# Will this change to a Trainium2 kernel pass its check?

The kernel runs 3 model parts in a row (qformer, siglip, santa) on the 8 cores of one Trainium2 chip. It is written with Tile and Bass and kept as a source tree under src/, which a build step joins into one file. The check builds it, runs it in the instruction-level simulator with the race detector on, and compares the outputs with a reference. The source before the change passes.

## The change

~~~diff
--- a/src/common/setup.py
+++ b/src/common/setup.py
@@ -14,9 +14,9 @@
         s.hand(k.warm.source, b)
         nc.vector.wait_ge(sem, 16)
         s.dve.did(nc.vector.tensor_copy(c.ident[:], c.id32[:]))
-        for t, (view, source) in zip(p.x_nat, qformer_load.tokens(k, p)):
+        for t, queue, (view, source) in zip(p.x_nat, (act, act, sp), qformer_load.tokens(k, p)):
             sem = take()
-            act.dma_start(out=view, in_=source).then_inc(sem, 16)
+            queue.dma_start(out=view, in_=source).then_inc(sem, 16)
             s.counted(sem, 16, t)
     k.act_pid = act.partition_id()
     for t, view, source in qformer_load.value_weights(k, p):
@@ -38,7 +38,6 @@
         for stack in (k.stack3, k.stack4):
             s.pool.settle()
             s.pool.did(nc.gpsimd.memset(stack.raw[:], 0.0))
-    qformer_load.memory(k, p, k.stream)
     qformer_load.norm_vectors(k, k.stack2)
     more_vectors(k, "vectors2", act, k.stack2)
 def more_vectors(k, name, queue, stack, extra=()):
--- a/src/common/stream.py
+++ b/src/common/stream.py
@@ -1,4 +1,4 @@
-SLOTS = 8
+SLOTS = 12
 RUN = 768
 def chunks(n, run=RUN):
     parts = -(-n // run)
--- a/src/qformer/cross_attention.py
+++ b/src/qformer/cross_attention.py
@@ -3,11 +3,12 @@
 from src.qformer import heads
 from src.qformer.config import SCALE
 from src.qformer.plan import CROSS
-def queries(k, s, p):
+def query_bias(k, s, p):
     a = p.b_cq.make(k, s, lambda j, i: p.w_cq[:, j, :], 6, "q_b_a", [(0, 1, 128, "q_b_cq", 0)], 2)
     for line in (s.dve, s.act, s.pool):
         line.wait(a)
     s.act.wait(heads.mask_bias(k, s, p, p.b_cq.col(0), 1))
+def queries(k, s, p):
     ps = k.arena.bank(3)[:, 0:256]
     a = s.pe.did(chain(k.nc, ps, [(p.w_cq[:, j, :], p.x[0].block(j)) for j in range(6)]))
     heads.queries(k, s, p, ps, a, lambda lo, hi: p.b_cq.col(0, lo, hi), 1)
--- a/src/qformer/layer.py
+++ b/src/qformer/layer.py
@@ -18,20 +18,22 @@
     with Section(k, "q_keys") as s:
         turned = memory.turn(k, s, p, range(1, 6))
         inputs.turn_own(k, s, p, 3, k.stack2.turn(k, s, 4))
-        memory.keys(k, s, p, 0, 2, turned)
+        memory.keys(k, s, p, 0, 6, turned)
         s.pe.wait(*turned.values())
     with Section(k, "q_out0") as s:
         ps, a = project(k, s, lambda c: p.w_o[:, c, :], lambda c: p.mix_got[0][:, c, :], 8, 6, 0)
         marks = []
-        fill = [lambda s: memory.keys(k, s, p, 2, 4), lambda s: memory.keys(k, s, p, 4, 7)]
-        fill += [lambda s: marks.append(memory.keys(k, s, p, 7, 11)), lambda s: memory.keys_out(k, s, p, 1, marks[0])]
+        fill = [lambda s: memory.keys(k, s, p, 6, 9), lambda s: memory.keys(k, s, p, 9, 12)]
+        fill += [lambda s: marks.append(memory.keys(k, s, p, 12, 22)), lambda s: memory.keys_out(k, s, p, 1, marks[0])]
         residual.close(k, s, p, ps, (a,), ("q_g_a", "q_b_a", None), fill)
         memory.keys_out(k, s, p, 0, marks[0])
     p.x[0].send(k)
     k.x.within_pair("k", p.kT, p.k_give)
 def cross_queries(k, p):
     with Section(k, "q_cross_q") as s:
-        memory.values(k, s, p)
+        memory.values(k, s, p, (0,))
+        cross_attention.query_bias(k, s, p)
+        memory.values(k, s, p, (1,))
         for give in p.v_give:
             s.hand(give, (s.act, s.act.n), (s.dve, s.dve.n))
         cross_attention.queries(k, s, p)
--- a/src/qformer/load.py
+++ b/src/qformer/load.py
@@ -31,15 +31,14 @@
 def value_weights(k, p):
     own = own_columns(k.act_pid)
     return [(p.w_v, p.w_v[:], blocks(k, "w_v")[:, :, own]), (p.row_v, p.row_v[:], k.ins["qformer_b_v"][own].unsqueeze(0))]
-def memory(k, p, st):
+def first(k, p, st):
+    x = k.ins["qformer_x"]
     src = k.ins["qformer_mem"].rearrange("(t p) f -> p t f", p=128)
     for t, cols in zip(p.mem_nat, (slice(0, 768), slice(768, 1408))):
-        st.load(t, (t[:], src[:, :, cols]), queue=k.nc.scalar)
-def first(k, p, st):
-    x = k.ins["qformer_x"]
-    st.load(p.w_ck, (p.w_ck[:], blocks(k, "w_ck")))
+        st.load(t, (t[:], src[:, :, cols]))
     st.load(p.x_own, (p.x_own[0:12, :], x[bass.ds(k.pid * 12, 12), :]), (p.x_own[12:32, :], x[bass.ds(k.pid * 20 + 96, 20), :]))
     out_weights(k, "w_o", p.w_o, st)
+    st.load(p.w_ck, (p.w_ck[:], blocks(k, "w_ck")))
 def cross(k, p, st):
     st.load(p.w_cv, (p.w_cv[:], blocks(k, "w_cv")))
     st.load(p.w_cq, (p.w_cq[:], blocks(k, "w_cq")[:, :, own_columns(k.pid)]))
--- a/src/qformer/memory.py
+++ b/src/qformer/memory.py
@@ -21,11 +21,11 @@
             s.hand(TURN[g % len(TURN)], freed[g])
     return freed
 def keys(k, s, p, lo, hi, turned={}):
-    for j in range(lo, hi):
-        if j % 2 == 0 and j // 2 in turned:
-            s.pe.wait(turned[j // 2])
-        for h in range(2):
-            ins = k.nc.tensor.matmul(k.arena.bank(KEYS[h]), lhsT=p.w_ck[:, j, 64 * h : 64 * h + 128], rhs=p.memT[:, j, :], start=j == 0, stop=j == 10)
+    for i in range(lo, hi):
+        j, h = divmod(i, 2)
+        if i % 4 == 0 and i // 4 in turned:
+            s.pe.wait(turned[i // 4])
+        ins = k.nc.tensor.matmul(k.arena.bank(KEYS[h]), lhsT=p.w_ck[:, j, 64 * h : 64 * h + 128], rhs=p.memT[:, j, :], start=j == 0, stop=j == 10)
     return s.pe.did(ins)
 def keys_out(k, s, p, h, ready):
     ps, bias, give = k.arena.bank(KEYS[h]), k.col(f"q_b_ck{h}"), p.k_give[h]
@@ -37,9 +37,10 @@
         a = line.did(k.nc.scalar.activation(give[:], ps, ACT.Identity, bias=bias))
     s.hand(KEYS[h], a)
     s.hand(give, a)
-def values(k, s, p):
+def values(k, s, p, banks):
     nc = k.nc
-    for b, bank in enumerate(VALUES):
+    for b in banks:
+        bank = VALUES[b]
         ps = k.arena.bank(bank)[:, 0:384].rearrange("p (t c) -> p t c", c=192)
         for t in range(2):
             at = 128 * (2 * b + t)
--- a/src/qformer/self_attention.py
+++ b/src/qformer/self_attention.py
@@ -31,11 +31,10 @@
     return keys, units, values, made
 def run(k, s, p, work, beside):
     keys, units, values, made = work
-    values(0)
     units = [(p.qz[:, u, :], p.kT_self[:], [keys, *units[u]]) for u in range(3)]
     groups = heads.whole(lambda t: p.v_self[:, t, :])
     nothing = lambda s: None
-    fill = [nothing, lambda s: values(1), nothing, nothing, beside]
+    fill = [nothing, lambda s: values(0), lambda s: values(1), nothing, beside]
     a = attend(k, s, units, 2, (groups, made), SCALE, SELF, k.attn.views(3, 2), heads.finish(k, s, p), fill)
     s.hand(p.mix_give, a)
 
~~~

## Review

The change alters several sections of src/qformer/layer.py. This read is to find out the whole order of sections, and which tiles each one hands on.

~~~text
$ cat -n src/qformer/layer.py | sed -n '1,80p'
1	from concourse import mybir
2	from src.common.ffn import down, up
3	from src.common.lines import Section
4	from src.common.out_proj import project
5	from src.common.warm import warm
6	from src.qformer import cross_attention, inputs, memory, residual, self_attention
7	from src.qformer.config import FF_BLOCKS
8	ALU = mybir.AluOpType
9	def self_half(k, p):
10	    with Section(k, "q_in") as s:
11	        warm(k, 5)
12	        inputs.turn_x(k, s, p)
13	    with Section(k, "q_self") as s:
14	        work = self_attention.project(k, s, p)
15	        self_attention.run(k, s, p, work, lambda s: memory.turn(k, s, p, range(0, 1)))
16	    k.x.scatter("mix0", p.mix_got[0][:], p.mix_give[:])
17	def first_out(k, p):
18	    with Section(k, "q_keys") as s:
19	        turned = memory.turn(k, s, p, range(1, 6))
20	        inputs.turn_own(k, s, p, 3, k.stack2.turn(k, s, 4))
21	        memory.keys(k, s, p, 0, 2, turned)
22	        s.pe.wait(*turned.values())
23	    with Section(k, "q_out0") as s:
24	        ps, a = project(k, s, lambda c: p.w_o[:, c, :], lambda c: p.mix_got[0][:, c, :], 8, 6, 0)
25	        marks = []
26	        fill = [lambda s: memory.keys(k, s, p, 2, 4), lambda s: memory.keys(k, s, p, 4, 7)]
27	        fill += [lambda s: marks.append(memory.keys(k, s, p, 7, 11)), lambda s: memory.keys_out(k, s, p, 1, marks[0])]
28	        residual.close(k, s, p, ps, (a,), ("q_g_a", "q_b_a", None), fill)
29	        memory.keys_out(k, s, p, 0, marks[0])
30	    p.x[0].send(k)
31	    k.x.within_pair("k", p.kT, p.k_give)
32	def cross_queries(k, p):
33	    with Section(k, "q_cross_q") as s:
34	        memory.values(k, s, p)
35	        for give in p.v_give:
36	            s.hand(give, (s.act, s.act.n), (s.dve, s.dve.n))
37	        cross_attention.queries(k, s, p)
38	        k.stack3.turn(k, s, 0)
39	        warm(k, 6)
40	    k.x.within_pair("v", p.v, p.v_give)
41	def cross_half(k, p):
42	    with Section(k, "q_cross") as s:
43	        s.act.touch(k.attn.pT, k.attn.recip)
44	        s.dve.touch(k.attn.diag, k.attn.maxes, p.mix_give)
45	        cross_attention.run(k, s, p)
46	        warm(k, 7)
47	    k.x.scatter("mix1", p.mix_got[1][:], p.mix_give[:])
48	def second_out(k, p):
49	    with Section(k, "q_out1") as s:
50	        s.dve.wait(p.b_co.make(k, s, lambda c, j: p.w_co[:, c, 128 * j : 128 * j + 128], 8, "q_b_cv", [(0, 6, 128, "q_b_co", 0)], 3))
51	        s.dve.did(k.nc.vector.tensor_tensor(p.xb[:], p.xb[:], p.b_co.wide(6, 32), ALU.add))
52	        s.dve.settle()
53	        ps, a = project(k, s, lambda c: p.w_co[:, c, :], lambda c: p.mix_got[1][:, c, :], 8, 6, 0)
54	        residual.close(k, s, p, ps, (a,), ("q_g_c", "q_b_c", "q_b_down"), [lambda s: warm(k, 2), lambda s: warm(k, 3)])
55	        p.b_up.make(k, s, lambda j, m: p.w_up[:, j, 128 * m : 128 * m + 128], 6, "q_b_c", [(0, 3, 128, "q_b_up", 0)], 4)
56	        warm(k, 18)
57	        k.nc.scalar.preload_act_table_set("gelu_apprx_tanh_and_others")
58	    p.x[1].send(k)
59	def ffn(k, p):
60	    with Section(k, "q_ffn") as s:
61	        marks = up(k, s, p.w_up, p.x[1], FF_BLOCKS, p.b_up.col, p.hid, (0, 1, 2))
62	        k.stack4.turn(k, s, 5)
63	        down(k, s, p.w_down, p.hid, marks, p.y, 0, FF_BLOCKS, (3, 4))
64	    p.y.send(k, 0)
65	    with Section(k, "q_down") as s:
66	        down(k, s, p.w_down, p.hid, [], p.y, 1, FF_BLOCKS, (6,))
67	        k.nc.scalar.preload_act_table_set("natural_log_exp_and_others")
68	        warm(k, 16)
69	    p.y.send(k, 1)
70	def close(k, s, p):
71	    s.dve.touch(k.norm.near, p.r, p.y0T)
72	    ps, a = p.y.fold(k, s, 0)
73	    fill = [lambda s: warm(k, 2), lambda s: warm(k, 3), lambda s: warm(k, 4)]
74	    return residual.close(k, s, p, ps, (a,), ("q_g_m", "q_b_m", None), fill, end=True)
~~~

The change splits memory.keys and memory.values by index. This read of src/qformer/memory.py is to find out the banks, the turn groups and the hand-overs before the change.

~~~text
$ cat -n src/qformer/memory.py | sed -n '1,80p'
1	from concourse import mybir
2	from src.common.matmul import chain
3	from src.common.turn import turn_blocks
4	from src.qformer.plan import KEYS, TURN, VALUES
5	ALU = mybir.AluOpType
6	ACT = mybir.ActivationFunctionType
7	def turn(k, s, p, groups):
8	    freed = {}
9	    for g in groups:
10	        lo, hi = 2 * g, min(2 * g + 2, 11)
11	        nat, first = (p.mem_nat[0], 0) if hi <= 6 else (p.mem_nat[1], 6)
12	        if g - len(TURN) in freed:
13	            s.pe.wait(freed[g - len(TURN)])
14	        views = [nat[:, t, 128 * (j - first) : 128 * (j - first) + 128] for j in range(lo, hi) for t in range(4)]
15	        ps, ins = turn_blocks(k, views, TURN[g % len(TURN)], 128)
16	        a = s.pe.did(ins)
17	        line, copy = (s.act, k.nc.scalar.copy) if g in (1, 3) else (s.dve, k.nc.vector.tensor_copy)
18	        line.wait(a)
19	        freed[g] = line.did(copy(p.memT[:, lo:hi, :].rearrange("p j (t r) -> p (j t) r", r=128), ps))
20	        if g + len(TURN) not in groups:
21	            s.hand(TURN[g % len(TURN)], freed[g])
22	    return freed
23	def keys(k, s, p, lo, hi, turned={}):
24	    for j in range(lo, hi):
25	        if j % 2 == 0 and j // 2 in turned:
26	            s.pe.wait(turned[j // 2])
27	        for h in range(2):
28	            ins = k.nc.tensor.matmul(k.arena.bank(KEYS[h]), lhsT=p.w_ck[:, j, 64 * h : 64 * h + 128], rhs=p.memT[:, j, :], start=j == 0, stop=j == 10)
29	    return s.pe.did(ins)
30	def keys_out(k, s, p, h, ready):
31	    ps, bias, give = k.arena.bank(KEYS[h]), k.col(f"q_b_ck{h}"), p.k_give[h]
32	    line = (s.act, s.dve)[h]
33	    line.wait(ready)
34	    if h:
35	        a = line.did(k.nc.vector.tensor_scalar(give[:], ps, bias, None, ALU.add))
36	    else:
37	        a = line.did(k.nc.scalar.activation(give[:], ps, ACT.Identity, bias=bias))
38	    s.hand(KEYS[h], a)
39	    s.hand(give, a)
40	def values(k, s, p):
41	    nc = k.nc
42	    for b, bank in enumerate(VALUES):
43	        ps = k.arena.bank(bank)[:, 0:384].rearrange("p (t c) -> p t c", c=192)
44	        for t in range(2):
45	            at = 128 * (2 * b + t)
46	            ins = chain(nc, ps[:, t, :], [(p.memT[:, j, at : at + 128], p.w_cv[:, j, :]) for j in range(11)])
47	        a = s.pe.did(ins)
48	        line, copy = (s.dve, nc.vector.tensor_copy) if b else (s.act, nc.scalar.copy)
49	        line.wait(a)
50	        for h in range(2):
51	            out = p.v_give[h][:, 256 * b : 256 * b + 256].rearrange("p (t c) -> p t c", c=128)
52	            a = line.did(copy(out, ps[:, :, 64 * h : 64 * h + 128]))
53	        s.hand(bank, a)
~~~

The change moves values(0) from ahead of attend into a fill step. This read of src/qformer/self_attention.py is to find out what values writes, in which bank, and who reads it.

~~~text
$ cat -n src/qformer/self_attention.py | sed -n '1,80p'
1	from concourse import mybir
2	from src.common.attend import attend
3	from src.common.matmul import chain
4	from src.qformer import heads
5	from src.qformer.config import SCALE
6	from src.qformer.plan import SELF
7	ALU = mybir.AluOpType
8	ACT = mybir.ActivationFunctionType
9	def project(k, s, p):
10	    nc, a, pe, act, ones = k.nc, k.arena, s.pe, s.act, k.consts.ones
11	    kps, qps = a.bank(3)[:, 0:256], a.bank(4)[:, 0:256]
12	    vps = a.bank(5)[:, 0:256].rearrange("p (t c) -> p t c", c=128)
13	    m = pe.did(chain(nc, kps, [(p.w_k[:, j, :], p.xT[:, j, :]) for j in range(6)]))
14	    n = pe.did(chain(nc, qps, [(p.w_q[:, j, :], p.xT[:, j, :]) for j in range(6)]))
15	    turned = k.stack.turn(k, s, 6)
16	    s.hand(6, turned)
17	    for line in (act, s.dve, s.pool):
18	        line.wait(turned)
19	    act.wait(m)
20	    keys = act.did(nc.scalar.activation(p.kT_self[:], kps, ACT.Identity, bias=k.col("q_b_k")))
21	    act.wait(heads.mask_bias(k, s, p, k.col("q_b_q"), 0))
22	    m = n
23	    units = heads.queries(k, s, p, qps, m, lambda lo, hi: k.col("q_b_q", parts=hi - lo, start=lo), 0)
24	    made = []
25	    def values(t):
26	        chain(nc, vps[:, t, :], [(p.xT[:, j, 128 * t : 128 * t + 128], p.w_v[:, j, :]) for j in range(6)], stop=False)
27	        m = pe.did(nc.tensor.matmul(vps[:, t, :], lhsT=ones[0:1, :], rhs=p.row_v[:], start=False, stop=True))
28	        if t:
29	            act.wait(m)
30	            made.append(act.did(nc.scalar.copy(p.v_self[:], vps)))
31	    return keys, units, values, made
32	def run(k, s, p, work, beside):
33	    keys, units, values, made = work
34	    values(0)
35	    units = [(p.qz[:, u, :], p.kT_self[:], [keys, *units[u]]) for u in range(3)]
36	    groups = heads.whole(lambda t: p.v_self[:, t, :])
37	    nothing = lambda s: None
38	    fill = [nothing, lambda s: values(1), nothing, nothing, beside]
39	    a = attend(k, s, units, 2, (groups, made), SCALE, SELF, k.attn.views(3, 2), heads.finish(k, s, p), fill)
40	    s.hand(p.mix_give, a)
~~~

values(1) appends its mark to the made list in a fill step, and keys uses KEYS banks. Open hazards: PSUM banks shared, made read too early. Which banks does src/qformer/plan.py give?

~~~text
$ cat -n src/qformer/plan.py | sed -n '1,80p'
1	from src.common.arena import BF, F32
2	from src.common.attend import Rings
3	from src.common.carry import Carried
4	from src.common.halves import Gathered, Scattered
5	SELF = Rings(rows=(0, 1), shifted=(2, 3), sums=(5,), outputs=(4,))
6	CROSS = Rings(rows=(0, 1), shifted=(2, 3), sums=(5,), outputs=(4, 6))
7	TURN = (7, 0, 1, 2)
8	KEYS, VALUES = (6, 5), (4, 1)
9	CUTS = (0, 6)
10	class Plan:
11	    def __init__(self, m):
12	        p = m.early.put
13	        self.w_q, self.w_k, self.w_v, self.w_cq = (p(n, [128, 6, 128], BF) for n in ("w_q", "w_k", "w_v", "w_cq"))
14	        self.x_nat = [p("x_nat0", [96, 768], BF), p("x_nat1", [80, 768], BF), p("x_nat2", [80, 768], BF)]
15	        self.x_own = p("x_own", [32, 768], BF)
16	        self.mem_nat = [p("mem_nat0", [128, 4, 768], BF), p("mem_nat1", [128, 4, 640], BF)]
17	        self.w_ck, self.w_cv = (p(n, [128, 11, 192], BF) for n in ("w_ck", "w_cv"))
18	        self.memT = p("memT", [128, 11, 512], BF)
19	        p = m.outs.put
20	        self.w_o, self.w_co = (p(n, [128, 8, 768], BF) for n in ("w_o", "w_co"))
21	        p = m.kept.put
22	        self.y0T = p("y0T", [128, 6, 32], BF)
23	        self.y0 = p("y0", [32, 768], BF)
24	        p = m.work.put
25	        self.w_up = p("w_up", [128, 6, 384], BF)
26	        self.w_down = p("w_down", [128, 3, 768], BF)
27	        self.xT = p("xT", [128, 6, 256], BF)
28	        self.row_v = p("q_row_v", [1, 128], BF)
29	        self.masked_bias = p("masked_bias", [128, 2], F32)
30	        self.b_cq, self.b_up, self.b_co = Carried(p, "c_b_cq", 1), Carried(p, "c_b_up", 3), Carried(p, "c_b_co", 6)
31	        self.qz = p("qz", [128, 3, 128], BF)
32	        self.kT = p("kT", [128, 2, 512], BF)
33	        self.v = p("v", [128, 2, 4 * 128], BF)
34	        self.kT_self = p("kT_self", [128, 256], BF)
35	        self.v_self = p("v_self", [128, 2, 128], BF)
36	        self.k_give, self.v_give = ([p(f"{n}_give{h}", [128, 512], BF) for h in range(2)] for n in "kv")
37	        self.mix_give = p("mix_give", [128, 8, 32], BF)
38	        self.mix_got = [p(f"mix_got{n}", [128, 8, 32], BF) for n in (0, 1)]
39	        self.xb = p("xb", [128, 6, 32], F32)
40	        self.r = p("r", [128, 6, 32], F32)
41	        x0 = Gathered(p, "x0", CUTS, 32)
42	        self.x = [x0, Gathered(p, "x1", CUTS, 32, x0.give)]
43	        self.hid = p("hid", [128, 3, 256], BF)
44	        self.y = Scattered(p, "y", (0, 4, 6))
45	    def shared(self):
46	        return [self.kT, self.v, *self.mix_got, *self.x[0].all, *self.x[1].all, *self.y.got]
~~~

In src/qformer/plan.py VALUES is banks 4 and 1, TURN is 7, 0, 1, 2, KEYS is 6 and 5, and SELF uses sums 5 and outputs 4. The run in src/qformer/self_attention.py passes fill and made to attend, and values(1) now runs one fill step later. This read of src/common/attend.py is to find out where made is read.

~~~text
$ cat -n src/common/attend.py | sed -n '1,80p'
1	from concourse import mybir
2	from src.common.arena import BF, F32
3	from src.common.matmul import chain
4	from src.common.warm import BANK
5	ALU = mybir.AluOpType
6	ACT = mybir.ActivationFunctionType
7	class Rings:
8	    def __init__(self, rows, shifted, sums, outputs):
9	        self.rows, self.shifted, self.sums, self.outputs = rows, shifted, sums, outputs
10	    def banks(self):
11	        return [*self.rows, *self.shifted, *self.sums, *self.outputs]
12	def attend(k, s, units, tiles, values, scale, rings, scratch, finish, fill=()):
13	    nc, ones, ident = k.nc, k.consts.ones, k.consts.ident
14	    pe, act, dve = s.pe, s.act, s.dve
15	    diag, pT, maxes, recip = scratch
16	    pieces = -(-tiles // 4)
17	    each = tiles // pieces
18	    groups, value_marks = values
19	    fill, read, turned, exped, freed, summed = list(fill), [], [], [], [], []
20	    def maxima(u):
21	        q, keys, ready = units[u]
22	        pe.wait(*ready)
23	        for c in range(pieces):
24	            i = u * pieces + c
25	            if i >= len(rings.rows):
26	                pe.wait(read[i - len(rings.rows)])
27	            ps = k.arena.bank(rings.rows[i % len(rings.rows)])[:, 0 : 128 * each]
28	            a = pe.did(nc.tensor.matmul(ps, lhsT=q, rhs=keys[:, 128 * each * c : 128 * each * (c + 1)], start=True, stop=True))
29	            dve.wait(a)
30	            read.append(dve.did(nc.vector.tensor_reduce(maxes[:, 2 * u + c : 2 * u + c + 1], ps, mybir.AxisListType.X, ALU.max)))
31	        top, a = maxes[:, 2 * u : 2 * u + 1], read[-1]
32	        if pieces == 2:
33	            dve.wait(a)
34	            a = dve.did(nc.vector.tensor_tensor(top, top, maxes[:, 2 * u + 1 : 2 * u + 2], ALU.max))
35	        dve.wait(a)
36	        turned.append(dve.did(nc.vector.tensor_scalar(diag[:, u, :], ident[:], top, -1.0, ALU.mult, ALU.mult)))
37	    def weights(u):
38	        q, keys, _ = units[u]
39	        pe.wait(turned[u])
40	        for c in range(pieces):
41	            i = u * pieces + c
42	            if i >= len(rings.shifted):
43	                pe.wait(exped[i - len(rings.shifted)])
44	            ps = k.arena.bank(rings.shifted[i % len(rings.shifted)])[:, 0 : 128 * each]
45	            shift = diag[:, u, :].unsqueeze(1).broadcast_to([128, each, 128])
46	            nc.tensor.matmul(ps, lhsT=ones[:], rhs=shift, start=True, stop=False)
47	            for t in range(each):
48	                at = 128 * (each * c + t)
49	                ins = nc.tensor.matmul(ps[:, 128 * t : 128 * t + 128], lhsT=keys[:, at : at + 128], rhs=q, start=False, stop=t == each - 1)
50	            a = pe.did(ins)
51	            act.wait(a)
52	            exped.append(act.did(nc.scalar.activation(pT[:, u, each * c : each * (c + 1), :], ps, ACT.Exp, scale=scale)))
53	    def weigh(u):
54	        if u >= len(rings.sums):
55	            pe.wait(summed[u - len(rings.sums)])
56	        if u >= len(rings.outputs):
57	            pe.wait(freed[u - len(rings.outputs)])
58	        total = k.arena.bank(rings.sums[u % len(rings.sums)])[:, 0:128]
59	        for c in range(pieces):
60	            pe.wait(exped[u * pieces + c])
61	            pairs = [(ones[:], pT[:, u, t, :]) for t in range(each * c, each * (c + 1))]
62	            ins = chain(nc, total, pairs, start=c == 0, stop=c == pieces - 1)
63	        a = pe.did(ins)
64	        r = recip[:, 128 * (u % 4) : 128 * (u % 4) + 128]
65	        act.wait(a)
66	        a = act.did(nc.scalar.activation(r, total, ACT.Ln))
67	        summed.append(a)
68	        act.wait(a)
69	        inverse = act.did(nc.scalar.activation(r, r, ACT.Exp, scale=-1.0))
70	        pe.wait(*value_marks)
71	        o = k.arena.bank(rings.outputs[u % len(rings.outputs)])
72	        for rows, cols, value in groups(u):
73	            ins = chain(nc, o[rows, cols], [(value(t), pT[:, u, t, :]) for t in range(tiles)])
74	        a = pe.did(ins)
75	        freed.append(finish(u, o, r, (inverse, a)))
76	    n, lead = len(units), 1 if len(rings.rows) == 2 else 2
77	    for step in range(n + lead + 1):
78	        if step < n:
79	            maxima(step)
80	        if fill:
~~~

The attend lines up to 80 show made read by weigh through pe.wait(*value_marks) at line 70. This read of the rest of src/common/attend.py is to find out at which step weigh(0) runs against fill.

~~~text
$ cat -n src/common/attend.py | sed -n '76,110p'
76	    n, lead = len(units), 1 if len(rings.rows) == 2 else 2
77	    for step in range(n + lead + 1):
78	        if step < n:
79	            maxima(step)
80	        if fill:
81	            fill.pop(0)(s)
82	        if 0 <= step - lead < n:
83	            weights(step - lead)
84	        if 0 <= step - lead - 1:
85	            weigh(step - lead - 1)
86	    last = [(rings.rows, read[-1]), (rings.shifted, exped[-1]), (rings.sums, summed[-1]), (rings.outputs, freed[-1])]
87	    for banks, mark in last:
88	        for bank in banks:
89	            if bank != BANK:
90	                s.hand(bank, mark)
91	    s.hand(k.attn.pT, (pe, pe.n))
92	    for t in (k.attn.diag, k.attn.maxes, k.attn.recip):
93	        s.hand(t, freed[-1])
94	    return freed[-1]
95	class Scratch:
96	    def __init__(self, put):
97	        self.diag, self.pT = put("a_diag", [128, 4, 128], BF), put("a_pT", [128, 24, 128], BF)
98	        self.maxes, self.recip = put("a_maxes", [128, 8], F32), put("a_recip", [128, 512], F32)
99	        self.tensors = [self.diag, self.pT, self.maxes, self.recip]
100	    def views(self, units, tiles):
101	        weights = self.pT[:, 0 : units * tiles, :].rearrange("p (u t) q -> p u t q", t=tiles)
102	        return self.diag, weights, self.maxes, self.recip
~~~

query_bias calls p.b_cq.make with bank argument 2 between the two value banks. This read of src/common/carry.py is to find out which bank, waits and marks make uses.

~~~text
$ cat -n src/common/carry.py | sed -n '1,60p'
1	from concourse import mybir
2	from src.common.arena import F32
3	from src.common.matmul import chain
4	ALU = mybir.AluOpType
5	class Carried:
6	    def __init__(self, put, name, n):
7	        self.cols = put(name, [128, n], F32)
8	    def make(self, k, s, w, nb, norm_bias, parts, bank):
9	        ps = k.arena.bank(bank)
10	        for first, n, rows, _, _ in parts:
11	            for i in range(first, first + n):
12	                ins = chain(k.nc, ps[0:rows, i : i + 1], [(w(j, i), k.col16(norm_bias, j)) for j in range(nb)])
13	        a = s.pe.did(ins)
14	        s.dve.wait(a)
15	        for first, n, rows, name, at in parts:
16	            base = k.cols(name, at, n)[0:rows, :]
17	            a = s.dve.did(k.nc.vector.tensor_tensor(self.cols[0:rows, first : first + n], ps[0:rows, first : first + n], base, ALU.add))
18	        return a
19	    def wide(self, n, width):
20	        return self.cols[:, 0:n].unsqueeze(2).broadcast_to([128, n, width])
21	    def col(self, i, lo=0, hi=128):
22	        return self.cols[lo:hi, i : i + 1]
~~~

attend runs weigh(0) at step 2, after fill index 2, where values(1) now sits; line 60 waits on exped[0] before the sums matmul in bank 5, and made waits only at line 70. This read of src/common/matmul.py asks whether chain adds a wait.

~~~text
$ cat -n src/common/matmul.py | sed -n '1,40p'
1	def chain(nc, out, pairs, start=True, stop=True):
2	    last = len(pairs) - 1
3	    for i, (lhsT, rhs) in enumerate(pairs):
4	        ins = nc.tensor.matmul(out, lhsT=lhsT, rhs=rhs, start=start and i == 0, stop=stop and i == last)
5	    return ins
~~~

chain adds no wait. The fill steps of q_out0 run through residual.close while banks 6 and 5 hold open key sums. This read of src/qformer/residual.py is to find out which banks and steps close uses beside them.

~~~text
$ cat -n src/qformer/residual.py | sed -n '1,60p'
1	from concourse import mybir
2	from src.common.norm import layer_norm, total
3	from src.qformer.config import EPS
4	from src.qformer.plan import CUTS
5	ALU = mybir.AluOpType
6	def close(k, s, p, ps, ready, names, fill=(), end=False):
7	    nc, dve, wide = k.nc, s.dve, k.wide
8	    gain, bias, following = names
9	    x = p.x[0]
10	    def emit(lo, hi, scaled, rstd):
11	        to = p.y0T if end else x.give[x.part(lo)]
12	        if end:
13	            dve.did(nc.vector.tensor_tensor(scaled, scaled, rstd, ALU.mult))
14	            dve.settle()
15	            dve.did(nc.vector.tensor_tensor(to[:], scaled, wide(bias, 32), ALU.add))
16	        else:
17	            s.hand(to, dve.did(nc.vector.tensor_tensor(to[:], scaled, rstd, ALU.mult)))
18	    cuts = (0, 6) if end else CUTS
19	    layer_norm(k, s, total(k, ps, p.xb, p.r), ready, 6, 0, 32, EPS, lambda lo, hi: wide(gain, 32, lo, hi), 1, cuts, emit, fill)
20	    if end:
21	        return dve, dve.n
22	    view = lambda t: t[:, 0:192].rearrange("p (j t) -> p j t", t=32)
23	    rstd = k.norm.rstd[:].unsqueeze(1).broadcast_to([128, 6, 32])
24	    dve.did(nc.vector.tensor_tensor(p.xb[:], view(k.norm.out), rstd, ALU.mult))
25	    for name in (bias, following) if following else (bias,):
26	        dve.settle()
27	        dve.did(nc.vector.tensor_tensor(p.xb[:], p.xb[:], wide(name, 32), ALU.add))
~~~

The residual lines pass fill onward to a norm. This read of src/common/norm.py is to find out which banks the norm holds and at which points fill runs.

~~~text
$ cat -n src/common/norm.py | sed -n '1,70p'
1	from concourse import mybir
2	from src.common.arena import BF, F32
3	from src.common.matmul import chain
4	ALU = mybir.AluOpType
5	ACT = mybir.ActivationFunctionType
6	class Norm:
7	    def __init__(self, put):
8	        self.cen, self.out, self.sq = put("n_cen", [128, 288], F32), put("n_out", [128, 288], F32), put("n_sq", [128, 288], BF)
9	        self.near, self.rstd = put("n_near", [128, 288], BF), put("n_rstd", [128, 32], F32)
10	def total(k, ps, xb, r):
11	    def make(view):
12	        out = r[:] if view is None else view
13	        ins = k.nc.vector.tensor_tensor(out, ps, xb[:], ALU.add)
14	        return (out, ins) if view is None else ins
15	    return make
16	def layer_norm(k, s, x, ready, own, twice, width, eps, gain, bank, cuts, emit, fill=()):
17	    nc, norm, ones = k.nc, k.norm, k.consts.ones
18	    pe, act, dve, pool = s.pe, s.act, s.dve, s.pool
19	    n = own + twice
20	    view = lambda t, m: t[:, 0 : m * width].rearrange("p (j t) -> p j t", t=width)
21	    over = lambda ap, m: ap.unsqueeze(1).broadcast_to([128, m, width])
22	    cen, sq, out, rstd = view(norm.cen, own), view(norm.sq, own), view(norm.out, n), norm.rstd[:, 0:width]
23	    mean, var = (k.arena.bank(b)[:, 0:width] for b in (bank, bank + 1))
24	    fill, near = list(fill), x
25	    if callable(x):
26	        near, total = view(norm.near, own), x
27	        dve.wait(*ready)
28	        ready = [dve.did(total(near))]
29	        x, a = total(None)
30	        dve.wait(dve.did(a))
31	    if fill:
32	        fill.pop(0)(s)
33	    pe.wait(*ready)
34	    a = pe.did(chain(nc, mean, [(ones[:], near[:, j, :]) for j in [*range(own), *range(twice)]]))
35	    dve.wait(a)
36	    centered = dve.did(nc.vector.scalar_tensor_tensor(cen, over(mean, own), -1.0 / (128 * n), x, ALU.mult, ALU.add))
37	    pool.wait(centered)
38	    g = pool.did(nc.gpsimd.tensor_tensor(out[:, 0:own, :], cen, gain(0, own), ALU.mult))
39	    if twice:
40	        pool.settle()
41	        g = pool.did(nc.gpsimd.tensor_tensor(out[:, own:n, :], cen[:, 0:twice, :], gain(own, n), ALU.mult))
42	    dve.settle()
43	    a = dve.did(nc.vector.tensor_tensor(sq, cen, cen, ALU.mult))
44	    if fill:
45	        fill.pop(0)(s)
46	    pe.wait(a)
47	    a = pe.did(chain(nc, var, [(ones[:], sq[:, j, :]) for j in [*range(own), *range(twice)]]))
48	    act.wait(a)
49	    a = act.did(nc.scalar.activation(rstd, var, ACT.Ln, scale=1.0 / (128 * n), bias=k.consts.eps(eps)))
50	    s.hand(bank, centered)
51	    s.hand(bank + 1, a)
52	    act.wait(a)
53	    a = act.did(nc.scalar.activation(rstd, rstd, ACT.Exp, scale=-0.5))
54	    if fill:
55	        fill.pop(0)(s)
56	    dve.wait(a, g)
57	    for lo, hi in zip(cuts, cuts[1:]):
58	        emit(lo, hi, out[:, lo:hi, :], over(rstd, hi - lo))
59	    if fill:
60	        fill.pop(0)(s)
~~~

residual.close with layer_norm uses banks 1 and 2, apart from key banks 6 and 5. This search in src is to find out every place where v_self, value_marks or made is written or waited on, so that no other wait that can cover the copy out of bank 5 is missed.

~~~text
$ grep -rnE 'v_self|value_marks|made|exped|pe\.wait' src
src/common/norm.py:33:    pe.wait(*ready)
src/common/norm.py:46:    pe.wait(a)
src/common/ffn.py:31:                    pe.wait(ready[m])
src/common/attend.py:18:    groups, value_marks = values
src/common/attend.py:19:    fill, read, turned, exped, freed, summed = list(fill), [], [], [], [], []
src/common/attend.py:22:        pe.wait(*ready)
src/common/attend.py:26:                pe.wait(read[i - len(rings.rows)])
src/common/attend.py:39:        pe.wait(turned[u])
src/common/attend.py:43:                pe.wait(exped[i - len(rings.shifted)])
src/common/attend.py:52:            exped.append(act.did(nc.scalar.activation(pT[:, u, each * c : each * (c + 1), :], ps, ACT.Exp, scale=scale)))
src/common/attend.py:55:            pe.wait(summed[u - len(rings.sums)])
src/common/attend.py:57:            pe.wait(freed[u - len(rings.outputs)])
src/common/attend.py:60:            pe.wait(exped[u * pieces + c])
src/common/attend.py:70:        pe.wait(*value_marks)
src/common/attend.py:86:    last = [(rings.rows, read[-1]), (rings.shifted, exped[-1]), (rings.sums, summed[-1]), (rings.outputs, freed[-1])]
src/qformer/self_attention.py:24:    made = []
src/qformer/self_attention.py:30:            made.append(act.did(nc.scalar.copy(p.v_self[:], vps)))
src/qformer/self_attention.py:31:    return keys, units, values, made
src/qformer/self_attention.py:33:    keys, units, values, made = work
src/qformer/self_attention.py:36:    groups = heads.whole(lambda t: p.v_self[:, t, :])
src/qformer/self_attention.py:39:    a = attend(k, s, units, 2, (groups, made), SCALE, SELF, k.attn.views(3, 2), heads.finish(k, s, p), fill)
src/qformer/layer.py:22:        s.pe.wait(*turned.values())
src/qformer/plan.py:35:        self.v_self = p("v_self", [128, 2, 128], BF)
src/qformer/memory.py:13:            s.pe.wait(freed[g - len(TURN)])
src/qformer/memory.py:26:            s.pe.wait(turned[j // 2])
src/santa/attention.py:29:        pe.wait(turned[u])
src/santa/attention.py:41:    pe.wait(a)
src/siglip/rest.py:17:        s.pe.wait(a)
src/siglip/attention.py:28:    s.pe.wait(*ready)
~~~

The search printed every pe.wait in src/: among those attend reaches, line 70 alone waits on made, after the sums matmul of bank 5.

## Verdict

1. Self-attention: values(1) moves from fill step 1 to fill step 2. It fills vps in bank 5, and ACT copies vps to v_self (self_attention.py 25-30). SELF.sums is bank 5 too (plan.py 5); weigh(u) writes its columns 0:128 (attend.py 58-62).
2. Before: with two row banks, lead is 1, so weigh(0) runs in step 2 and weights(0) in step 1, behind fill 1 (attend.py 76-85). The copy preceded exp(0) on ACT, so the wait on exped[0] (line 60) covered it.
3. Now: exp(0) precedes the copy on ACT. PE runs values(1), weights(1), then the sums matmul of weigh(0). Its wait is exped[0]; it does not cover the copy. The wait on made is at line 70, after that matmul. chain adds no wait. PE overwrites bank 5 unordered with ACT's read.
4. Keys: six, three, three and ten matmuls keep the order; group 1's wait falls at i = 4, later groups at layer.py 22. layer_norm uses banks 1 and 2, keys 6 and 5. Closed.
5. query_bias uses bank 2, values 4 and 1; DVE, ACT and Pool wait for b_cq. Closed.
6. Heaviest: step 3, a data race in bank 5.

Forecast: data race.

## The check

~~~text
tile_stack_qformer_siglip_santa.py: 45 modules, 1587 lines
E   concourse.bass_interp.WorkerRaceCondition: Worker process crashed during simulation: 1 (exit code 1), 2 (exit code 1), 3 (exit code 1), 4 (exit code 1), 5 (exit code 1), 6 (exit code 1), 7 (exit code 1), 8 (exit code 1)
E   Worker 1 raised bass_rust.PsumBankConflict: PSUM bank conflict (core 0): Activation READ(bank5) and the earlier PE WRITE(bank5) both use PSUM bank 5, partitions 0-31, and nothing orders them: the earlier instruction is PE instruction #60 and engine Activation is only synchronized with PE instructions through #56. Two engines may not access one 2048-byte PSUM bank within the same 32-partition quadrant at the same time, reads included and whether or not their bytes overlap (here partitions 0-127 on PE and 0-127 on Activation): the bank is one single-ported RAM per partition and the hardware does not arbitrate. On trn2 the NEFF runs to completion and NRT reports TRAINIUM_NC_ERROR_TYPE_PSUM_COLLISION (NRT_EXEC_COMPLETED_WITH_ERR, code 1004), a colliding read can return corrupted data and a colliding Activation or DVE write is mostly dropped; measured for every pairing of a PE write, an Activation read or write and a DVE read or write in one block, clean across quadrants and across banks. Order the two with a semaphore wait, or put them on different banks. (neuron-cc's scheduler fence
E   Prior Instruction I-432 :  PE Matmult wait:S[line_act]>=4 out=[dt.float32@bank5_set:[[512, 128], [1, 128]]] in=[dt.bfloat16@timed_kernel/a_pT_104_set:[[3072, 128], [1, 128]], dt.bfloat16@timed_kernel/ones_96_set:[[128, 128], [1, 128]]] start_tensor_calc=True stop_tensor_calc=False tile_size=(128, 128) tile_position=(0, 0)  layer=timed_kernel
E   Current Instruction I-424 : ACT TensorCopy wait:S[line_pe]>=12 out=[dt.bfloat16@timed_kernel/v_self_149_set:[[256, 128], [1, 256]]] in=[dt.float32@bank5_set:[[512, 128], [1, 256]]]  update:S[line_act]++1 layer=timed_kernel
E   Prior WRITE AP: PhysicalAccessPattern(ap=[[512, 128], [1, 128]], offset=0, dtype=dt.float32, dynamic_ap_info=None, memref='bank5', memsetref='bank5_set', shape_register=None, bass_ap=None)
E   Current READ AP: PhysicalAccessPattern(ap=[[512, 128], [1, 256]], offset=0, dtype=dt.float32, dynamic_ap_info=None, memref='bank5', memsetref='bank5_set', shape_register=None, bass_ap=None)
E   Prior Instruction Traceback:
E     File "test_sim_stack_qformer_siglip_santa.py", line 1161, in test_tile_stack_qformer_siglip_santa
E       _rtest()
E     File "test_sim_stack_qformer_siglip_santa.py", line 867, in test_tile_stack_qformer_siglip_santa
E       _ret = tile_stack_qformer_siglip_santa_kernel(tc, ins, outs)
E     File "src/main.py:14, in tile_stack_qformer_siglip_santa_kernel
E       schedule__run(tc, ins, outs)
E     File "src/schedule.py:69, in schedule__run
E       qformer_layer__self_half(k, p)
E     File "src/qformer/layer.py:15, in qformer_layer__self_half
E       qformer_self_attention__run(k, s, p, work, lambda s: qformer_memory__turn(k, s, p, range(0, 1)))
E     File "src/qformer/self_attention.py:38, in qformer_self_attention__run
E       a = common_attend__attend(k, s, units, 2, (groups, made), qformer_config__SCALE, qformer_plan__SELF, k.attn.views(3, 2), qformer_heads__finish(k, s, p), fill)
E     File "src/common/attend.py:85, in common_attend__attend
E       weigh(step - lead - 1)
E     File "src/common/attend.py:62, in weigh
E       ins = common_matmul__chain(nc, total, pairs, start=c == 0, stop=c == pieces - 1)
E     File "src/common/matmul.py:4, in common_matmul__chain
E       ins = nc.tensor.matmul(out, lhsT=lhsT, rhs=rhs, start=start and i == 0, stop=stop and i == last)
E   Current Instruction Traceback:
E     File "test_sim_stack_qformer_siglip_santa.py", line 1161, in test_tile_stack_qformer_siglip_santa
E       _rtest()
E     File "test_sim_stack_qformer_siglip_santa.py", line 867, in test_tile_stack_qformer_siglip_santa
E       _ret = tile_stack_qformer_siglip_santa_kernel(tc, ins, outs)
E     File "src/main.py:14, in tile_stack_qformer_siglip_santa_kernel
E       schedule__run(tc, ins, outs)
E     File "src/schedule.py:69, in schedule__run
E       qformer_layer__self_half(k, p)
E     File "src/qformer/layer.py:15, in qformer_layer__self_half
E       qformer_self_attention__run(k, s, p, work, lambda s: qformer_memory__turn(k, s, p, range(0, 1)))
E     File "src/qformer/self_attention.py:38, in qformer_self_attention__run
E       a = common_attend__attend(k, s, units, 2, (groups, made), qformer_config__SCALE, qformer_plan__SELF, k.attn.views(3, 2), qformer_heads__finish(k, s, p), fill)
E     File "src/common/attend.py:81, in common_attend__attend
E       fill.pop(0)(s)
...
E       fill = [nothing, lambda s: values(0), lambda s: values(1), nothing, beside]
E     File "src/qformer/self_attention.py:30, in values
E       made.append(act.did(nc.scalar.copy(p.v_self[:], vps)))
E   (The other workers' errors are in this exception's `raised`, and on stderr.)
1 failed
~~~

## Finding the cause

The run confirmed the race in bank 5: the sums matmul at attend.py line 62 waits for line_act 4, and the copy reads unordered. This search asks which callers pass value marks to attend, since moving that wait affects them.

~~~text
$ grep -rnE 'attend\(' src
src/common/attend.py:12:def attend(k, s, units, tiles, values, scale, rings, scratch, finish, fill=()):
src/qformer/self_attention.py:38:    a = attend(k, s, units, 2, (groups, made), SCALE, SELF, k.attn.views(3, 2), heads.finish(k, s, p), fill)
src/qformer/cross_attention.py:18:    a = attend(k, s, units, 8, (heads.whole(lambda t: v[:, 128 * t : 128 * t + 128]), []), SCALE, CROSS, k.attn.views(3, 8), heads.finish(k, s, p))
src/siglip/attention.py:53:    a = attend(k, s, units, 2, (groups, values), SCALE, ATTEND, k.attn.views(4, 2), finish, fill)
~~~

The search lists the callers of attend, and the earlier search showed a wait in src/siglip/attention.py. This read asks which marks and fills the siglip part passes.

~~~text
$ cat -n src/siglip/attention.py | sed -n '1,60p'
1	from concourse import mybir
2	from src.common.arena import BF
3	from src.common.attend import attend
4	from src.common.halves import spans
5	from src.common.matmul import chain
6	from src.siglip.config import SCALE
7	from src.siglip.plan import ATTEND
8	ALU = mybir.AluOpType
9	ACT = mybir.ActivationFunctionType
10	def project(k, s, p):
11	    nc, pe, x = k.nc, s.pe, p.x[0]
12	    ps, marks = [k.arena.bank(bank)[0:108, 0:256] for bank in (4, 5, 6, 3)], []
13	    for part, (lo, hi) in enumerate(spans(x.cuts)):
14	        for i in range(4):
15	            ins = chain(nc, ps[i], [(p.w_qkv[:, j, i, :], x.block(j)) for j in range(lo, hi)], start=not part, stop=bool(part))
16	            if not part:
17	                continue
18	            a, bias = pe.did(ins), p.b_pack.col(i, 0, 108)
19	            if i % 2:
20	                s.act.wait(a)
21	                marks.append(s.act.did(nc.scalar.activation(p.qk[:, i, :], ps[i], ACT.Identity, bias=bias)))
22	            else:
23	                s.dve.wait(a)
24	                marks.append(s.dve.did(nc.vector.tensor_scalar(p.qk[:, i, :], ps[i], bias, None, ALU.add)))
25	    return marks
26	def turn_values(k, s, p, ready):
27	    ps = k.arena.bank(4, BF)[:, 0:352].rearrange("p (t i c) -> p t i c", t=2, c=44)
28	    s.pe.wait(*ready)
29	    for t in range(2):
30	        for i in range(4):
31	            ins = k.nc.tensor.transpose(ps[:, t, i, :], p.qk[64:108, i, 128 * t : 128 * t + 128], k.consts.ident[64:108, 64:108])
32	    a = s.pe.did(ins)
33	    s.act.wait(a)
34	    return s.act.did(k.nc.scalar.copy(p.v[:].rearrange("p t (i c) -> p t i c", c=36), ps[:, :, :, 8:44]))
35	def run(k, s, p):
36	    marks = project(k, s, p)
37	    values = []
38	    fill = [lambda s: None, lambda s: values.append(turn_values(k, s, p, marks))]
39	    units = [(p.qk[0:72, 2 * h, 128 * a : 128 * a + 128], p.qk[0:72, 2 * h + 1, :], marks[2 * h : 2 * h + 2]) for h in range(2) for a in range(2)]
40	    cuts = ((64, slice(0, 64), slice(0, 128)), (32, slice(64, 72), slice(128, 256)))
41	    def groups(u):
42	        at = 72 * (u // 2)
43	        for step, dims, cols in cuts:
44	            row, n = step * (u // 2), dims.stop - dims.start
45	            yield slice(row, row + n), cols, lambda t, lo=at + dims.start, n=n: p.v[:, t, lo : lo + n]
46	    def finish(u, o, r, marks):
47	        s.dve.wait(*marks)
48	        for (rows, cols, _), give in zip(groups(u), (p.mix_give, p.ext_give)):
49	            out = give[rows, 4 * (u % 2) : 4 * (u % 2) + 4, :]
50	            halves = [ap.rearrange("p (s t) -> p s t", t=32) for ap in (o[rows, cols], r[rows, :])]
51	            a = s.dve.did(k.nc.vector.tensor_tensor(out, *halves, ALU.mult))
52	        return a
53	    a = attend(k, s, units, 2, (groups, values), SCALE, ATTEND, k.attn.views(4, 2), finish, fill)
54	    s.hand(p.mix_give, a)
55	    s.hand(p.ext_give, a)
~~~

The callers are three: self_attention passes made, cross_attention passes an empty list, and siglip/attention.py passes marks appended in fill 1, before weigh. Remaining question: does waiting on the marks before the sums matmul cure the bank 5 conflict?

The message names an ACT TensorCopy reading bank 5 (self_attention.py line 30) and an earlier PE Matmult writing bank 5 (attend.py line 62), which waits for line_act >= 4. That is exped[0]. The change moved values(1) from fill step 1 to fill step 2, in the fill list of self_attention.py. There weights(0) has already issued its exp on ACT in step 1, so the copy stands behind the exp that weigh(0) waits for at line 60. Before the change the copy stood ahead of it and was covered. PE goes on from values(1) through weights(1) to the sums of weigh(0) and writes columns 0:128 of the bank while ACT still has vps to read. The wait on made, at line 70, comes after the sums.

~~~diff
--- a/src/common/attend.py
+++ b/src/common/attend.py
@@ -51,6 +51,7 @@
             act.wait(a)
             exped.append(act.did(nc.scalar.activation(pT[:, u, each * c : each * (c + 1), :], ps, ACT.Exp, scale=scale)))
     def weigh(u):
+        pe.wait(*value_marks)
         if u >= len(rings.sums):
             pe.wait(summed[u - len(rings.sums)])
         if u >= len(rings.outputs):
@@ -67,7 +68,6 @@
         summed.append(a)
         act.wait(a)
         inverse = act.did(nc.scalar.activation(r, r, ACT.Exp, scale=-1.0))
-        pe.wait(*value_marks)
         o = k.arena.bank(rings.outputs[u % len(rings.outputs)])
         for rows, cols, value in groups(u):
             ins = chain(nc, o[rows, cols], [(value(t), pT[:, u, t, :]) for t in range(tiles)])
~~~

The bank 5 conflict should go away, because PE now waits for the ACT copy of vps before the sums matmul. The values matmuls stay in fill steps 1 and 2. The check likely passes; an undiscovered hazard later in the kernel, past the point where this run stopped, is the remaining risk.

~~~text
tile_stack_qformer_siglip_santa.py: 45 modules, 1587 lines
Relative error of output 0 in the simulator: 3.471e-03
Relative error of output 1 in the simulator: 4.517e-03
Relative error of output 2 in the simulator: 5.254e-03
1 passed
~~~

The fix was run again with one part left out at a time (lines of the changed kernel):
- src/common/attend.py:54: needed; without it: E   concourse.bass_interp.WorkerRaceCondition: Worker process crashed during simulation: 1 (exit code 1), 2 (exit code 1), 3 (exit code 1), 4 (exit code 1), 5 (exit code 1), 6 (exit code 1), 7 (exit c
- src/common/attend.py:70: not needed, the check passes without it.

What is left of the fix, which passes:

~~~diff
--- a/src/common/attend.py
+++ b/src/common/attend.py
@@ -51,6 +51,7 @@
             act.wait(a)
             exped.append(act.did(nc.scalar.activation(pT[:, u, each * c : each * (c + 1), :], ps, ACT.Exp, scale=scale)))
     def weigh(u):
+        pe.wait(*value_marks)
         if u >= len(rings.sums):
             pe.wait(summed[u - len(rings.sums)])
         if u >= len(rings.outputs):
~~~

## Why

The change moves values(1) from fill step 1 to fill step 2 in src/qformer/self_attention.py. Its ACT copy of vps (bank 5) into v_self then stands behind exp(0), whose mark exped[0] is what PE waits for in weigh(0) of src/common/attend.py before writing the sums into bank 5. The wait on made came after that write. The run reported PsumBankConflict between this PE write, waiting for line_act >= 4, and ACT's read. With pe.wait(*value_marks) at the start of weigh the check passed, whether the later wait was kept or removed; the fix without that line failed with WorkerRaceCondition.

In these versions, the sums write of weigh(0) in self-attention held where PE first waited for an ACT mark set by the vps copy or after it, and failed where the awaited mark came before the copy.

Read before the verdict: src/qformer/layer.py:1-80, src/qformer/memory.py:1-80, src/qformer/self_attention.py:1-80, src/qformer/plan.py:1-80, src/common/attend.py:1-80, src/common/attend.py:76-110, src/common/carry.py:1-60, src/common/matmul.py:1-40, src/qformer/residual.py:1-60, src/common/norm.py:1-70.
